# Will this change to a Trainium2 kernel pass its check?

The kernel runs 3 model parts in a row (f5, fnetb, gmlpl) on the 8 cores of one Trainium2 chip. It is written with Tile and Bass and kept as a source tree under src/, which a build step joins into one file. The check builds it, runs it in the instruction-level simulator with the race detector on, and compares the outputs with a reference. The source before the change passes.

## The change

~~~diff
--- a/src/common/exchange.py
+++ b/src/common/exchange.py
@@ -13,10 +13,11 @@
         buf = self.buffers[name]
         self.landed[name] = self.cc.wait_inc(self.sems[name], self.sent[name], acquire=[buf[:]], block_collective=first)
         return buf
-    def send(self, name, in_, pattern, **sizes):
-        self._send(name, [(self.buffers[name][:], in_, pattern)], "repeat", sizes)
-    def gather(self, name, in_, pattern, **sizes):
-        self.send(name, in_, pattern, **sizes)
+    def send(self, name, in_, pattern, rows=128):
+        buf = self.buffers[name]
+        self._send(name, [(buf[0:min(rows, buf.shape[0])], in_, pattern)], "repeat", {})
+    def gather(self, name, in_, pattern, rows=128):
+        self.send(name, in_, pattern, rows)
         return self.land(name)
     def send_packed(self, name, tile, n, w, sets=(0,), lo=0):
         buf, moves = self.buffers[name], []
@@ -26,9 +27,9 @@
                 a, b, at = max(lo, w * piece), min(hi, w * piece + w), n * piece + 32 * s
                 moves.append((buf[:, 2 * i:2 * i + 2, a - lo:b - lo], tile[at:at + 32, a - w * piece:b - w * piece], "R (p q) c -> S (R p) q c"))
         self._send(name, moves, "repeat", {"p": 16})
-    def gather_packed(self, name, *args):
+    def gather_packed(self, name, *args, first=False):
         self.send_packed(name, *args)
-        return self.land(name)
+        return self.land(name, first)
     def scatter(self, name, in_, first=False):
         flat = lambda t: t.rearrange("p a b -> p (a b)") if len(t.shape) == 3 else t
         self._send(name, [(flat(self.buffers[name][:]), flat(in_), "R (S p) f -> S (R p) f")], "rearrange", {})
--- a/src/common/ffn.py
+++ b/src/common/ffn.py
@@ -13,11 +13,15 @@
         self.xT = env.sb(f"{tag}_xT", [128, width // 128, 128])
         self.hid, self.hidT = env.sb(f"{tag}_hid", [128, hidden]), env.sb(f"{tag}_hidT", [128, hidden // 128, 128])
         self.turns, self.takers = 0, ("dve", "act")
-    def open_banks(self, up=True, down=True):
+    def open_up(self, bup):
+        env, n = self.env, len(self.banks) - 4
+        self.up_ps = [env.ps(f"{self.tag}_u{i}", self.banks[n + i]) for i in range(len(self.chunks))]
+        for ps, (at, size) in zip(self.up_ps, self.chunks):
+            packed.bias_first(self.nc, ps, self.G, size, self.H, bup, at)
+    def open_banks(self, down=True):
         env, tag, banks = self.env, self.tag, self.banks
         n = len(banks) - 4
         self.t_ps = [env.ps(f"{tag}_t{i}", banks[i], (128, 4, 128), BF) for i in range(n)]
-        self.up_ps = [env.ps(f"{tag}_u{i}", banks[n + i]) for i in range(len(self.chunks))] if up else []
         self.down_ps = env.ps(f"{tag}_d", banks[-1]) if down else None
         self.free = [None] * n
     def turn(self, s, src, blocks, out, tokens):
@@ -35,7 +39,7 @@
         mm = fill(self.env, busy, spare)
         if mm is not None and spare is not self.down_ps:
             s.ready(s.mark("pe", mm), spare)
-    def up(self, s, c, n_k, wup, bup, tokens):
+    def up(self, s, c, n_k, wup, tokens):
         at, size = self.chunks[c]
         s.need("pe", *tokens)
         mm = packed.rows_by_weight(self.nc, self.up_ps[c], self.G, size, self.H, pick(self.xT, self.G, self.W // 128), wup, n_k, at=at, opens=False)
@@ -46,16 +50,14 @@
         at, size = self.chunks[c]
         lo, cut, hi = at // 128, (at + size // 2) // 128, (at + size) // 128
         return [self.turn(s, self.hid, blocks, self.hidT, [token]) for blocks, token in zip((range(lo, cut), range(cut, hi)), (tokens[0], tokens[-1]))]
-    def ups(self, s, x, n_k, wup, bup, busy, spare):
+    def ups(self, s, x, n_k, wup, busy, spare):
         blocks = self.W // 128
         cut = (blocks + 1) // 2
-        for c, (at, size) in enumerate(self.chunks):
-            packed.bias_first(self.nc, self.up_ps[c], self.G, size, self.H, bup, at)
         ins = [self.turn(s, x, b, self.xT, []) for b in (range(0, cut), range(cut, blocks)) if len(b)]
         self.idle(s, busy, spare)
         gelu, outs = None, []
         for c in range(len(self.chunks)):
-            before, gelu = gelu, self.up(s, c, n_k, wup, bup, ins)
+            before, gelu = gelu, self.up(s, c, n_k, wup, ins)
             if c >= 1:
                 outs += self.turn_hidden(s, c - 1, before)
         s.ready(s.last("pe"), wup)
@@ -67,20 +69,20 @@
         s.need("pe", *turned)
         mm = packed.rows_by_weight(self.nc, self.down_ps, self.G, self.W, self.W, pick(self.hidT, self.G, self.H // 128), wdown, n_k, extra=extra, opens=False)
         s.mark("pe", mm)
-    def run(self, x, wup, bup, n_up, wdown, bdown, n_down, extra=None, busy=0):
+    def run(self, x, wup, n_up, wdown, bdown, n_down, extra=None, busy=0):
         self.open_banks()
-        tiles = [self.xT, self.hid, self.hidT, *self.t_ps, *self.up_ps, self.down_ps, x, bup, wdown, bdown, "ident", "zeros"]
+        tiles = [self.xT, self.hid, self.hidT, *self.t_ps, *self.up_ps, self.down_ps, x, wdown, bdown, "ident", "zeros"]
         with Section(self.env, self.tag, tiles) as s:
-            gelu, outs = self.ups(s, x, n_up, wup, bup, busy, self.down_ps)
+            gelu, outs = self.ups(s, x, n_up, wup, busy, self.down_ps)
             self.downs(s, gelu, outs, wdown, bdown, n_down, extra)
-    def run_in_two(self, x, wup, bup, n_up, wdown, bdown, n_down, busy=0):
+    def run_in_two(self, x, wup, n_up, wdown, bdown, n_down, busy=0):
         assert len(self.chunks) == 1
         self.open_banks(down=False)
         spare = self.env.ps("warm", BANK)
-        with Section(self.env, self.tag + "_up", [self.xT, self.hid, *self.t_ps, *self.up_ps, x, bup, "ident", "zeros"]) as s:
-            self.ups(s, x, n_up, wup, bup, busy, spare)
+        with Section(self.env, self.tag + "_up", [self.xT, self.hid, *self.t_ps, *self.up_ps, x, "ident", "zeros"]) as s:
+            self.ups(s, x, n_up, wup, busy, spare)
         yield
-        self.open_banks(up=False)
+        self.open_banks()
         self.takers, spare = ("act", "act"), self.env.ps("warm", BANK)
         with Section(self.env, self.tag + "_down", [self.hid, self.hidT, *self.t_ps, self.down_ps, wdown, bdown, "ident", "zeros"]) as s:
             self.downs(s, [None], [], wdown, bdown, n_down, busy=busy, spare=spare)
--- a/src/f5/block.py
+++ b/src/f5/block.py
@@ -29,6 +29,8 @@
     norm = norms.Norm(env, f"ln_{name}", group.G, W, C.EPS, banks["norm"])
     yield
     packed.rows_by_weight(nc, ps, group.G, W, W, lambda k: mixT[:, k, :], w["wo"], 8, opens=False)
+    core = ffn.Ffn(env, name, group.G, W, 2 * W, banks["ffn"])
+    core.open_up(w["bup"])
     yield
     nc.vector.tensor_tensor(tmp[:], ps[:, 0:W], mod["gate_a"][:], ALU.mult)
     nc.vector.tensor_tensor(x1[:], tmp[:], w[f"own_{name}"][:], ALU.add)
@@ -40,8 +42,7 @@
     h = env.sb(f"h_{name}", [128, W])
     norm.apply(x1[:], mod["scale"][:], mod["shift"][:], tmp[:], h[:])
     yield
-    core = ffn.Ffn(env, name, group.G, W, 2 * W, banks["ffn"])
-    weights = (w["wup"], w["bup"], 8, w["wdown"], w["bdown"], 16)
+    weights = (w["wup"], 8, w["wdown"], w["bdown"], 16)
     if group is C.LATE:
         core.run(h, *weights, busy=busy)
     else:
--- a/src/f5/config.py
+++ b/src/f5/config.py
@@ -21,7 +21,7 @@
 WUP = Blocks("wup", 8, HID, 1, "f5_mod", "f5_early")
 WDOWN = Blocks("wdown", 16, D, 4, "f5_front", "f5_early")
 WEIGHTS = [WO, WUP, WDOWN]
-BUFFERS = {"mod_rows": ([32, 512], F32), "mod_rest": ([32, 2, 512], F32), **{f"got{g}": ([128, 2, 128], BF) for g in range(3)},
+BUFFERS = {"mod_rows": ([32, 512], F32), "mod_rest": ([128, 2, 512], F32), **{f"got{g}": ([128, 2, 128], BF) for g in range(3)},
            **{f"y{g}_all": ([128, 2, 768], BF) for g in (2, 1)}}
 REST_BUFFERS = {"y_early_all": ([128, 2, 1024], BF), "y_late_end": ([128, 4, 256], BF)}
 PLAN = [
--- a/src/f5/layer.py
+++ b/src/f5/layer.py
@@ -23,6 +23,7 @@
     w = env.w
     q, k, v = heads
     qkv.fill(env, heads)
+    modulation.clear(env, ex)
     xT = [env.sb(f"xT{u}", [128, 8, 384]) for u in range(2)]
     stage, tables = front.run(env, xT), rope.tables(env, *w["rope"])
     sc = modulation.silu_column(env, w["cond"], lambda: next(stage))
@@ -114,7 +115,7 @@
     next(early)
     for which, name, bank in ((4, "scale", 5), (3, "shift", 6), (5, "gate_f", 3)):
         spread(C.EARLY, which, name, bank)
-    warm(env, 2, 2)
+    warm(env, 2)
     y_late = run_to_end(late)
     every = {s: ex.gather_packed(f"y{1 + s}_all", y_late, 64, 512, (s,)) for s in (1, 0)}
     for _ in range(2):
--- a/src/f5/modulation.py
+++ b/src/f5/modulation.py
@@ -53,6 +53,9 @@
     return mine
 def send(ex, mine):
     return ex.gather("mod_rows", mine[0:128:32, :], "R j c -> S (R j) c")
+def clear(env, ex):
+    for lo, hi in ((32, 64), (64, 128)):
+        env.nc.gpsimd.memset(ex["mod_rest"][lo:hi], 0.0)
 class Rest:
     def __init__(self, env, b):
         self.products = [Product(env, f"mod_ps_{i}", (4, 0)[i], which) for i, which in enumerate(REST)]
@@ -70,7 +73,7 @@
         for i, product in enumerate(self.products):
             high, low = pair(self.mine, i)
             env.nc.vector.tensor_tensor(low, product.ps[:], high, ALU.subtract)
-        return ex.gather("mod_rest", self.mine[0:128:32, :, :], "R j b c -> S (R j) b c")
+        return ex.gather("mod_rest", self.mine[0:128:32, :, :], "R j b c -> S (R j) b c", 32)
 def pair(tile, i):
     both = tile[:, i, :].bitcast(BF)
     return both[:, 0:512], both[:, 512:1024]
@@ -93,7 +96,7 @@
         for g in range(group.G):
             half, at = divmod(w * g, 512)
             j = 2 * REST[of].index(which) + half
-            mm = env.nc.tensor.matmul(ps[g * n:g * n + n, 0:w], env.consts.sum4[0:32, j:j + 1].to_broadcast([32, n]), part[:, at:at + w], start=i == 0, stop=i == 1)
+            mm = env.nc.tensor.matmul(ps[g * n:g * n + n, 0:w], env.consts.sum4[:, j:j + 1].to_broadcast([128, n]), part[:, at:at + w], start=i == 0, stop=i == 1)
     return mm
 def spread(env, rest, group, which, name, bank):
     ps, out = env.ps(f"{name}_ps_{group.name}", bank), env.fp(f"{name}_{group.name}", [128, group.W])
--- a/src/fnetb/ffn.py
+++ b/src/fnetb/ffn.py
@@ -4,7 +4,7 @@
 def run(env, ex, sub, g, x1, banks, aside=False, keep_warm=0, before=0):
     nc, w = env.nc, env.w
     tag = f"fn{sub}{g}"
-    every = ex.gather_packed(f"m{sub}_all{g}", x1, 64, C.W, (g,))
+    every = ex.gather_packed(f"m{sub}_all{g}", x1, 64, C.W, (g,), first=g == 1)
     yield
     block = split.block_in_steps if aside else split.block
     parts = yield from block(env, tag, every, w[f"wup{sub}"], w[f"bup_c{sub}"], w[f"wdown{sub}"], C.D, banks[0:4])
--- a/src/gmlpl/enter.py
+++ b/src/gmlpl/enter.py
@@ -12,7 +12,7 @@
         for g in range(4):
             left, right, lo, size = terms[g][i]
             env.nc.tensor.matmul(ps[32 * g:32 * g + 32, lo:lo + size], left, right, start=True, stop=True)
-    warm(env, 2)
+    warm(env, 1)
     norm = norms.Norm(env, "ln_in", 4, 256, C.EPS, 1, 3)
     norm.measure(ps[:, 0:256])
     norm.root()
--- a/src/gmlpl/spatial.py
+++ b/src/gmlpl/spatial.py
@@ -1,6 +1,6 @@
 from src.common import norms, packed
 from src.common.section import Section
-from src.common.warm import fill, warm
+from src.common.warm import fill
 from src.common.env import ACT, ALU, F32
 from src.gmlpl import config as C
 def begin(env, b, bside):
@@ -46,7 +46,6 @@
         nc.tensor.matmul(out[:, 0:C.T].rearrange("p (q t) -> p q t", q=2), k.ones[0:1, 0:128], bpos, start=True, stop=False)
         for q in range(2):
             nc.tensor.matmul(out[:, 0:C.T], b_s[:, 128 * c:128 * c + 128], wposT[:, q, :], start=False, stop=False)
-    warm(env, 4)
     mv = env.sb("side_mv", [128, 2, 2], F32)
     for q in range(2):
         nc.vector.bn_aggr(mv[:, q, :], ps[:, q, :, :].rearrange("p r s -> p (r s)"))
--- a/src/schedule.py
+++ b/src/schedule.py
@@ -29,7 +29,7 @@
                 fillers = (lambda: (next(early), fnetb_tables.affine(env, 0, "b", (4, 0)), warm(env, 3),
                                     fnetb_tables.affine(env, 1, "a", (2, 3)), warm(env, 7)), lambda: env.enter("f5_early"))
                 slot = lambda s: every[s // 2][:, s % 2, :]
-                warm(env, 6, 3)
+                warm(env, 3, 3)
                 begun = mixing.begin(env, 0, slot, every[1])
                 x, complete = fnetb.first(env, ex, slot, [every[1], every[0]], (late, 64, 512), begun, fillers)
                 early = run_to_end(early)
@@ -65,7 +65,6 @@
     next(gm)
     next(cold)
     folded.join("gate", w["gm_gate"][0])
-    warm(env, 4)
     next(hot)
     next(hot, None)
     f5.store_late(env, every, 0, ex.landed["h_all"])
~~~

## Review

The change touches the exchange buffers, the ffn PSUM banks, the f5 modulation rest product and the fnetb landing. Between which yields does src/f5/block.py open the norm, the wo product and the ffn?

~~~text
$ cat -n src/f5/block.py | sed -n '1,70p'
1	from src.common import ffn, norms, packed
2	from src.common.cores import own_rows
3	from src.common.env import ALU, BF
4	from src.common.warm import warm
5	from src.f5 import config as C
6	def load_rows(env, group):
7	    x = env.sb(f"x_{group.name}", [128, group.W])
8	    env.stream.load(x, own_rows(x, env.ins["f5_x"], group.first, group.n_sets, env.pid, group.G))
9	    return x
10	def turn_mix(env, group, g, got, mixT, bank):
11	    nc, ps = env.nc, env.ps(f"got_ps{g}_{group.name}", bank, (128, 2, 128), BF)
12	    for q in range(2):
13	        landed = nc.tensor.transpose(ps[:, q, :], got[:, q, :], env.consts.ident[:])
14	    out = mixT[:, :, 32 * g:32 * g + 32].rearrange("e r (p q) -> e q r p", q=2)
15	    (nc.scalar.copy if g or group is C.EARLY else nc.vector.tensor_copy)(out, ps[:].rearrange("e q (r p) -> e q r p", r=8))
16	    return landed
17	def run(env, group, got, mod, w, banks, before, busy, meanwhile):
18	    nc, n, W, name = env.nc, group.rows, group.W, group.name
19	    mixT = env.sb(f"mixT_{name}", [128, 8, n])
20	    for g, mine in enumerate(got):
21	        turn_mix(env, group, g, mine, mixT, banks["got"][g])
22	        if mine is not got[-1]:
23	            warm(env, 2, 3)
24	    ps = env.ps(f"o_ps_{name}", banks["out"])
25	    packed.bias_first(nc, ps, group.G, W, W, w["bo"])
26	    tmp, x1 = env.fp(f"tmp_{name}", [128, W]), env.fp(f"x1_{name}", [128, W])
27	    for tile in (tmp, x1):
28	        nc.vector.memset(tile[0:1, 0:1], 0.0)
29	    norm = norms.Norm(env, f"ln_{name}", group.G, W, C.EPS, banks["norm"])
30	    yield
31	    packed.rows_by_weight(nc, ps, group.G, W, W, lambda k: mixT[:, k, :], w["wo"], 8, opens=False)
32	    yield
33	    nc.vector.tensor_tensor(tmp[:], ps[:, 0:W], mod["gate_a"][:], ALU.mult)
34	    nc.vector.tensor_tensor(x1[:], tmp[:], w[f"own_{name}"][:], ALU.add)
35	    yield
36	    warm(env, before)
37	    norm.measure(x1[:])
38	    meanwhile()
39	    norm.root()
40	    h = env.sb(f"h_{name}", [128, W])
41	    norm.apply(x1[:], mod["scale"][:], mod["shift"][:], tmp[:], h[:])
42	    yield
43	    core = ffn.Ffn(env, name, group.G, W, 2 * W, banks["ffn"])
44	    weights = (w["wup"], w["bup"], 8, w["wdown"], w["bdown"], 16)
45	    if group is C.LATE:
46	        core.run(h, *weights, busy=busy)
47	    else:
48	        yield from core.run_in_two(h, *weights, busy)
49	    ps = core.down_ps
50	    yield
51	    nc.vector.tensor_tensor(tmp[:], ps[:, 0:W], mod["gate_f"][:], ALU.mult)
52	    y = env.sb(f"y_{name}", [128, W if group is C.LATE else C.D])
53	    nc.vector.tensor_tensor(y[:, 0:W], tmp[:], x1[:], ALU.add)
54	    return y
55	def store(env, sets, first, width, behind=None):
56	    for g, every in sets.items():
57	        rows = env.outs[0][256 * g:256 * g + 256, first:first + width].rearrange("(p q) c -> p q c", q=2)
58	        env.stream.store(rows, every, behind)
~~~

The shared ffn source is opened as well, since the change moves its bias matmuls. How do open_banks, ups and run_in_two allocate PSUM banks and declare tiles to the section?

~~~text
$ cat -n src/common/ffn.py | sed -n '1,80p'
1	from src.common import packed
2	from src.common.env import ACT, BF
3	from src.common.section import Section
4	from src.common.warm import BANK, fill
5	def pick(xT, groups, blocks):
6	    n = 128 // groups
7	    return lambda k: xT[:, k % blocks, n * (k // blocks):n * (k // blocks) + n]
8	class Ffn:
9	    def __init__(self, env, tag, groups, width, hidden, banks):
10	        self.env, self.nc, self.tag, self.G, self.W, self.H = env, env.nc, tag, groups, width, hidden
11	        self.chunks = [(at, min(512, hidden - at)) for at in range(0, hidden, 512)]
12	        self.banks = banks
13	        self.xT = env.sb(f"{tag}_xT", [128, width // 128, 128])
14	        self.hid, self.hidT = env.sb(f"{tag}_hid", [128, hidden]), env.sb(f"{tag}_hidT", [128, hidden // 128, 128])
15	        self.turns, self.takers = 0, ("dve", "act")
16	    def open_banks(self, up=True, down=True):
17	        env, tag, banks = self.env, self.tag, self.banks
18	        n = len(banks) - 4
19	        self.t_ps = [env.ps(f"{tag}_t{i}", banks[i], (128, 4, 128), BF) for i in range(n)]
20	        self.up_ps = [env.ps(f"{tag}_u{i}", banks[n + i]) for i in range(len(self.chunks))] if up else []
21	        self.down_ps = env.ps(f"{tag}_d", banks[-1]) if down else None
22	        self.free = [None] * n
23	    def turn(self, s, src, blocks, out, tokens):
24	        i, engine = self.turns % len(self.t_ps), self.takers[self.turns % 2]
25	        self.turns += 1
26	        ps = self.t_ps[i]
27	        s.need("pe", self.free[i], *tokens)
28	        for j in blocks:
29	            mm = self.nc.tensor.transpose(ps[:, j - blocks.start, :], src[:, 128 * j:128 * j + 128], self.env.consts.ident[:])
30	        s.need(engine, s.mark("pe", mm))
31	        copy = self.nc.scalar.copy if engine == "act" else self.nc.vector.tensor_copy
32	        self.free[i] = s.mark(engine, copy(out[:, blocks.start:blocks.stop, :], ps[:, 0:len(blocks), :]))
33	        return self.free[i]
34	    def idle(self, s, busy, spare):
35	        mm = fill(self.env, busy, spare)
36	        if mm is not None and spare is not self.down_ps:
37	            s.ready(s.mark("pe", mm), spare)
38	    def up(self, s, c, n_k, wup, bup, tokens):
39	        at, size = self.chunks[c]
40	        s.need("pe", *tokens)
41	        mm = packed.rows_by_weight(self.nc, self.up_ps[c], self.G, size, self.H, pick(self.xT, self.G, self.W // 128), wup, n_k, at=at, opens=False)
42	        s.need("act", s.mark("pe", mm))
43	        cuts = (0, size // 2, size) if c == len(self.chunks) - 1 else (0, size)
44	        return [s.mark("act", self.nc.scalar.activation(self.hid[:, at + a:at + b], self.up_ps[c][:, a:b], ACT.Gelu_apprx_tanh)) for a, b in zip(cuts, cuts[1:])]
45	    def turn_hidden(self, s, c, tokens):
46	        at, size = self.chunks[c]
47	        lo, cut, hi = at // 128, (at + size // 2) // 128, (at + size) // 128
48	        return [self.turn(s, self.hid, blocks, self.hidT, [token]) for blocks, token in zip((range(lo, cut), range(cut, hi)), (tokens[0], tokens[-1]))]
49	    def ups(self, s, x, n_k, wup, bup, busy, spare):
50	        blocks = self.W // 128
51	        cut = (blocks + 1) // 2
52	        for c, (at, size) in enumerate(self.chunks):
53	            packed.bias_first(self.nc, self.up_ps[c], self.G, size, self.H, bup, at)
54	        ins = [self.turn(s, x, b, self.xT, []) for b in (range(0, cut), range(cut, blocks)) if len(b)]
55	        self.idle(s, busy, spare)
56	        gelu, outs = None, []
57	        for c in range(len(self.chunks)):
58	            before, gelu = gelu, self.up(s, c, n_k, wup, bup, ins)
59	            if c >= 1:
60	                outs += self.turn_hidden(s, c - 1, before)
61	        s.ready(s.last("pe"), wup)
62	        return gelu, outs
63	    def downs(self, s, gelu, outs, wdown, bdown, n_k, extra=None, busy=0, spare=None):
64	        turned = outs + self.turn_hidden(s, len(self.chunks) - 1, gelu)
65	        packed.bias_first(self.nc, self.down_ps, self.G, self.W, self.W, bdown)
66	        self.idle(s, busy, spare)
67	        s.need("pe", *turned)
68	        mm = packed.rows_by_weight(self.nc, self.down_ps, self.G, self.W, self.W, pick(self.hidT, self.G, self.H // 128), wdown, n_k, extra=extra, opens=False)
69	        s.mark("pe", mm)
70	    def run(self, x, wup, bup, n_up, wdown, bdown, n_down, extra=None, busy=0):
71	        self.open_banks()
72	        tiles = [self.xT, self.hid, self.hidT, *self.t_ps, *self.up_ps, self.down_ps, x, bup, wdown, bdown, "ident", "zeros"]
73	        with Section(self.env, self.tag, tiles) as s:
74	            gelu, outs = self.ups(s, x, n_up, wup, bup, busy, self.down_ps)
75	            self.downs(s, gelu, outs, wdown, bdown, n_down, extra)
76	    def run_in_two(self, x, wup, bup, n_up, wdown, bdown, n_down, busy=0):
77	        assert len(self.chunks) == 1
78	        self.open_banks(down=False)
79	        spare = self.env.ps("warm", BANK)
80	        with Section(self.env, self.tag + "_up", [self.xT, self.hid, *self.t_ps, *self.up_ps, x, bup, "ident", "zeros"]) as s:
~~~

The f5 configuration holds the buffers and the placement plan. Which lifetimes does it give mod_rest and its neighbours?

~~~text
$ cat -n src/f5/config.py | sed -n '1,80p'
1	from src.common import ffn, norms
2	from src.common.cores import EIGHT
3	from src.common.env import BF, F32
4	from src.common.stream import Blocks
5	T, D, HID, HEADS, DH = 768, 1024, 2048, 2, 64
6	EPS = 1e-6
7	SHARDS = {
8	    "f5_cond": (None, EIGHT), "f5_w_mod": (EIGHT, None),
9	    "f5_w_q": (None, EIGHT), "f5_w_k": (None, EIGHT), "f5_w_v": (None, EIGHT),
10	    "f5_b_q": (EIGHT,), "f5_b_k": (EIGHT,), "f5_b_v": (EIGHT,),
11	}
12	class Group:
13	    def __init__(self, name, first, n_sets):
14	        self.name, self.first, self.n_sets = name, first, n_sets
15	        self.slots = 2 * n_sets
16	        self.rows = 32 * n_sets
17	        self.G = 128 // self.rows
18	        self.W = D // self.G
19	LATE, EARLY = Group("late", 1, 2), Group("early", 0, 1)
20	WO = Blocks("wo", 8, D, 4, "f5_mod", "f5_ffn")
21	WUP = Blocks("wup", 8, HID, 1, "f5_mod", "f5_early")
22	WDOWN = Blocks("wdown", 16, D, 4, "f5_front", "f5_early")
23	WEIGHTS = [WO, WUP, WDOWN]
24	BUFFERS = {"mod_rows": ([32, 512], F32), "mod_rest": ([32, 2, 512], F32), **{f"got{g}": ([128, 2, 128], BF) for g in range(3)},
25	           **{f"y{g}_all": ([128, 2, 768], BF) for g in (2, 1)}}
26	REST_BUFFERS = {"y_early_all": ([128, 2, 1024], BF), "y_late_end": ([128, 4, 256], BF)}
27	PLAN = [
28	    ("condr", 256, "start", "f5_front"), ("cond_t", 512, "start", "f5_front"), ("cond_s", 512, "start", "f5_front"),
29	    ("cond_c", 32, "start", "f5_qkv"), ("bmod", 2048, "start", "f5_qkv"), ("mod_mine", 2048, "start", "f5_front"),
30	    ("mod_mine_b", 4096, "f5_mod", "f5_qkv"), ("vT0", 768, "f5_qkv", "f5_att"), ("vT1", 768, "f5_qkv", "f5_att"), ("mod_rows", 2048, "start", "f5_qkv"), ("mod_rest", 4096, "start", "f5_ffn"),
31	    ("mod_c", 64, "f5_mod", "f5_qkv"), ("mod1", 32, "f5_mod", "f5_qkv"), ("mod0", 32, "f5_mod", "f5_qkv"),
32	    ("x_st0", 96, "start", "f5_qkv"), ("x_st1", 96, "start", "f5_qkv"), ("x_mv0", 32, "start", "f5_qkv"), ("x_mv1", 32, "start", "f5_qkv"),
33	    ("xhat0", 2048, "x0", "f5_mod"), ("xhat1", 2048, "x0", "f5_mod"), ("xT0", 6144, "x0", "f5_att"), ("xT1", 6144, "x0", "f5_att"),
34	    ("bqkv", 768, "start", "f5_qkv"), ("c_q", 32, "f5_mod", "f5_qkv"), ("c_k", 32, "f5_mod", "f5_qkv"), ("c_v", 32, "f5_mod", "f5_att"),
35	    ("cs", 768, "start", "f5_qkv"), ("csT", 1536, "f5_mod", "f5_qkv"), ("rope", 768, "f5_mod", "f5_qkv"),
36	    ("rope_f", 1536, "start", "f5_qkv"), ("cosT", 1536, "f5_mod", "f5_qkv"), ("sinT", 1536, "f5_mod", "f5_qkv"),
37	    ("rope_c0", 768, "f5_qkv", "f5_qkv"), ("rope_c1", 768, "f5_qkv", "f5_qkv"),
38	    ("rope_s0", 768, "f5_qkv", "f5_qkv"), ("rope_s1", 768, "f5_qkv", "f5_qkv"),
39	    *((f"q_a{_h}{_g}", 512, "x1", "f5_att") for _h in range(2) for _g in range(3)),
40	    ("k_a0", 1536, "x1", "f5_att"), ("k_a1", 1536, "x1", "f5_att"),
41	    ("v_a", 1568, "x1", "f5_att"), ("neg_m", 32, "f5_att", "f5_att"),
42	    ("p0", 9216, "f5_att", "f5_att"), ("p1", 9216, "f5_att", "f5_att"), ("rec", 64, "f5_att", "f5_att"), ("sent", 32, "f5_att", "f5_att"),
43	    ("y1_all", 3072, "start", "gm_in"), ("y2_all", 3072, "start", "gm_in"), ("y_late_end", 2048, "fn1_mix", "gm_in"), ("y_early_all", 4096, "fn1_mix", "gm_in"),
44	]
45	for _g, _b in ((LATE, "f5_ffn"), (EARLY, "f5_early")):
46	    _n, _w = _g.name, _g.W
47	    PLAN += [(f"gate_a_{_n}", 4 * _w, "f5_att", _b), (f"gate_f_{_n}", 4 * _w, "f5_att", _b), (f"scale_{_n}", 4 * _w, "f5_att", _b), (f"shift_{_n}", 4 * _w, "f5_att", _b), (f"x_{_n}", 2 * _w, "f5_qkv" if _g is LATE else "f5_sent", _b),
48	             (f"mixT_{_n}", 16 * _g.rows, "f5_out", "f5_out" if _g is LATE else "f5_ffn"), (f"tmp_{_n}", 4 * _w, "f5_out", _b),
49	             (f"x1_{_n}", 4 * _w, "f5_out", _b), (f"h_{_n}", 2 * _w, "f5_out", _b),
50	             (f"y_{_n}", 2 * _w if _g is LATE else 2 * D, "f5_ffn", "gm_in")]
51	    PLAN += norms.plan(f"ln_{_n}", _g.G, "f5_out", _b) + ffn.plan(_n, _w, 2 * _w, "f5_out", _b)
52	for _g in range(3):
53	    PLAN += [(f"mix{_g}", 512, "f5_att", "f5_out"), (f"got{_g}", 512, "start", "f5_out" if _g else "f5_ffn")]
54	PLAN += [(f"x{_i}", 2048, "start" if _i < 2 else "x0", "f5_mod") for _i in range(6)]
55	PLAN += [(f"wmod{_m}", 2048, "start" if _m < 2 else "x0", "f5_mod" if _m < 2 else "f5_qkv") for _m in range(6)]
56	PLAN += [(f"w{_n}", 2048, "x0", "f5_qkv") for _n in "kqv"] + [(f"w{_n}_m{_i}", 1024, "f5_qkv", "f5_att") for _n in "kqv" for _i in range(2)]
57	for _w in WEIGHTS:
58	    PLAN += _w.plan()
~~~

How does the run part of src/f5/layer.py issue the got rounds, late and early blocks, spreads and gathers?

~~~text
$ cat -n src/f5/layer.py | sed -n '81,150p'
81	def run(env, ex):
82	    w = env.w
83	    heads = qkv.open_heads(env)
84	    attention, rest = head(env, ex, heads)
85	    env.enter("f5_att")
86	    mixed = attention.run()
87	    env.nc.scalar.activation(env.sb("table", [1, 8])[:], env.consts.zeros[0:1, 0:8], ACT.Gelu_apprx_tanh)
88	    got = {g: ex.scatter(f"got{g}", mixed[g][:]) for g in (1, 2)}
89	    sent = env.sb("sent", [16, 8])
90	    env.stream.hold(env.nc.gpsimd.tensor_copy(sent[:], mixed[2][0:16, 0, 0:8]))
91	    env.enter("f5_sent")
92	    got[0] = ex.scatter("got0", mixed[0][:])
93	    gmlpl_tables.mask(env, w["gm_pos"][0])
94	    mod = {"late": {}, "early": {}}
95	    def spread(group, which, name, bank):
96	        mod[group.name][name] = modulation.spread(env, rest, group, which, name, bank)
97	    late = block.run(env, C.LATE, [got[1], got[2]], mod["late"], w, dict(got=(0, 1), out=2, norm=None, ffn=(4, 5, 6, 3, 3, 7)), 3, 1,
98	                     lambda: (spread(C.LATE, 5, "gate_f", 7), warm(env, 6, 2)))
99	    early = block.run(env, C.EARLY, [got[0]], mod["early"], w, dict(got=(3,), out=1, norm=0, ffn=(5, 6, 2, 2, 2, 3)), 0, 3, lambda: warm(env, 6))
100	    next(late)
101	    spread(C.LATE, 2, "gate_a", 3)
102	    next(late)
103	    env.enter("f5_out")
104	    spread(C.LATE, 4, "scale", 4)
105	    spread(C.LATE, 3, "shift", 5)
106	    next(late)
107	    next(late)
108	    env.enter("f5_norm")
109	    next(late)
110	    env.consts.finish(env, w["late consts"])
111	    env.enter("f5_ffn")
112	    next(early)
113	    spread(C.EARLY, 2, "gate_a", 4)
114	    next(early)
115	    for which, name, bank in ((4, "scale", 5), (3, "shift", 6), (5, "gate_f", 3)):
116	        spread(C.EARLY, which, name, bank)
117	    warm(env, 2, 2)
118	    y_late = run_to_end(late)
119	    every = {s: ex.gather_packed(f"y{1 + s}_all", y_late, 64, 512, (s,)) for s in (1, 0)}
120	    for _ in range(2):
121	        next(early)
122	    w["ct"] = fnetb_tables.token_tables(env, w["ct_rows"])
123	    for sub in range(2):
124	        fnetb_tables.columns(env, sub, 1 + sub)
125	    fnetb_tables.affine(env, 0, "a", (4, 5))
126	    w["pos"] = gmlpl_tables.token_weights(env, *w["gm_pos"])
127	    return every, y_late, early
128	def send_late_end(ex, y_late):
129	    ex.gather_packed("y_late_end", y_late, 64, 512, (0, 1), 768)
130	def early_rows(env, y_early):
131	    norms.spread(env.nc, y_early, 4, (1, 2, 3))
132	def send_early(ex, y_early):
133	    ex.gather_packed("y_early_all", y_early, 32, 1024)
134	def store_late(env, every, s, behind=None):
135	    block.store(env, {1 + s: every[s][:]}, 0, 768, behind)
136	def store_rest(env, ex):
137	    block.store(env, {1 + s: ex["y_late_end"][:, 2 * s:2 * s + 2, :] for s in (0, 1)}, 768, 256)
138	    block.store(env, {0: ex["y_early_all"][:]}, 0, 1024)
~~~

The schedule ties the layers and rounds together. In which order does it run f5, fnetb and gmlpl, and which rounds enclose them?

~~~text
$ cat -n src/schedule.py | sed -n '1,80p'
1	from src.common import consts
2	from src.common.arena import Arena
3	from src.common.env import Env
4	from src.common.exchange import round_of
5	from src.common.order import run as run_to_end
6	from src.common.stream import Stream
7	from src.common.warm import warm
8	from src.f5 import config as f5_config, layer as f5
9	from src.fnetb import config as fnetb_config, layer as fnetb, mixing, tables as fnetb_tables
10	from src.gmlpl import config as gmlpl_config, layer as gmlpl, tables as gmlpl_tables
11	STAGES = ["start", "x0", "x1", "f5_mod", "f5_front", "f5_qkv", "f5_att", "f5_sent", "f5_out", "f5_norm", "f5_ffn",
12	          "fn0_mix", "fn0_ffn", "fn0_rest", "f5_early", "fn1_mix", "fn1_ffn", "fn1_early", "gm_in", "gm_mix", "gm_out", "end"]
13	LIMIT = 212800
14	def run(tc, ins, outs):
15	    plan = consts.PLAN + f5_config.PLAN + fnetb_config.PLAN + gmlpl_config.PLAN
16	    with tc.sbuf_pool(name="sbuf", bufs=1) as sbuf, tc.psum_pool(name="psum", bufs=1) as psum:
17	        env = Env(tc, ins, outs, Arena(sbuf, psum, plan, STAGES, LIMIT))
18	        env.stream = Stream(env)
19	        biases, norms = {**f5.BIASES, **fnetb.BIASES, **gmlpl.BIASES}, {**fnetb.NORM_ROWS, **gmlpl.NORM_ROWS}
20	        rows = [("f5_mod", name, lambda env, n=name: env.stream.row(n, env.ins[biases[n]])) for name in biases]
21	        rows += [("f5_qkv", f"row_{name}", lambda env, n=name: env.stream.row(n, env.ins[norms[n]])) for name in norms]
22	        late = [("f5_front", "late consts", lambda env: env.consts.late(env))]
23	        env.loads = f5.HEAD + f5.loads(rows, gmlpl.EARLY_LOADS) + late + fnetb.LOADS + gmlpl.LOADS + fnetb.LAST_LOADS
24	        with tc.manual_schedule():
25	            with round_of(env, {**f5_config.BUFFERS, **fnetb_config.FIRST_BUFFERS}) as ex:
26	                env.consts = consts.Consts(env, lambda: env.enter("start"))
27	                env.enter("x0")
28	                every, late, early = f5.run(env, ex)
29	                fillers = (lambda: (next(early), fnetb_tables.affine(env, 0, "b", (4, 0)), warm(env, 3),
30	                                    fnetb_tables.affine(env, 1, "a", (2, 3)), warm(env, 7)), lambda: env.enter("f5_early"))
31	                slot = lambda s: every[s // 2][:, s % 2, :]
32	                warm(env, 6, 3)
33	                begun = mixing.begin(env, 0, slot, every[1])
34	                x, complete = fnetb.first(env, ex, slot, [every[1], every[0]], (late, 64, 512), begun, fillers)
35	                early = run_to_end(early)
36	                begun, landed = mixing.begin(env, 1, x[0], x[1][0]), ex.landed["x1_all1"]
37	                complete()
38	                warm(env, 6)
39	            with round_of(env, {**f5_config.REST_BUFFERS, **fnetb_config.LAST_BUFFERS, **gmlpl_config.BUFFERS}) as ex:
40	                fnetb.resume(env, landed, "fn1_mix")
41	                tail(env, ex, mixing.run(env, 1, *x, begun), every, late, early)
42	def tail(env, ex, x1, every, late, early):
43	    env.enter("fn1_ffn")
44	    folded, w = gmlpl_tables.Folded(env, 1), env.w
45	    w["folded"] = folded
46	    hot, cold = fnetb.last(env, ex, 1, x1, (0, 1, 2, 3, 4)), fnetb.last(env, ex, 0, x1, (5, 6, 0, 1, 5))
47	    next(hot)
48	    next(cold)
49	    f5.early_rows(env, early)
50	    fnetb.resume(env, ex.landed["m1_all1"], "fn1_early")
51	    warm(env, 4)
52	    fnetb_tables.affine(env, 1, "b", (3, 4))
53	    gmlpl_tables.norms(env, (5, 6))
54	    folded.scale("side", w["gm_side"][0])
55	    folded.join("side", w["gm_side"][0])
56	    folded.side_bias(*w["gm_side"], 3)
57	    warm(env, 8)
58	    next(hot)
59	    next(cold)
60	    f5.send_early(ex, early)
61	    fnetb.resume(env, ex.landed["m1_got1q0"], "gm_in")
62	    folded.scale("gate", w["gm_gate"][0], by_act=True)
63	    y1 = next(hot)
64	    gm = gmlpl.run(env, ex, y1, cold)
65	    next(gm)
66	    next(cold)
67	    folded.join("gate", w["gm_gate"][0])
68	    warm(env, 4)
69	    next(hot)
70	    next(hot, None)
71	    f5.store_late(env, every, 0, ex.landed["h_all"])
72	    next(gm)
73	    folded.gate_bias(*w["gm_gate"], 7)
74	    next(cold)
75	    next(gm)
76	    f5.store_late(env, every, 1, ex.landed["side_got"])
77	    next(cold)
78	    next(gm)
79	    f5.send_late_end(ex, late)
80	    next(cold, None)
~~~

Named hazards: bank 2 and bank 3 held open longer, mod_rest growing to 128 partitions. Layer lines 122 to 126 run table builders with bank arguments 1, 2, 4 and 5 after the early block has opened bank 2; which PSUM bank does each function of fnetb/tables.py take?

~~~text
$ cat -n src/fnetb/tables.py | sed -n '1,80p'
1	from src.common.cores import own_rows
2	from src.common.env import BF
3	from src.common.stream import column, spread_row
4	from src.fnetb import config as C
5	def load_token_rows(env):
6	    out = []
7	    for name, key in (("ct_rows", "fnetb_cos_t"), ("st_rows", "fnetb_sin_t")):
8	        rows = env.sb(name, [64, C.T])
9	        env.stream.load(rows, own_rows(rows, env.ins[key], 0, 2, env.pid))
10	        out.append(rows)
11	    return out
12	def token_tables(env, loaded):
13	    nc = env.nc
14	    ct = env.sb("ct", [128, 4, 2, 64])
15	    ps = env.ps("ct_ps", 7, (128, 4, 2, 64), BF)
16	    for half, rows in enumerate(loaded):
17	        for s in range(4):
18	            first = 256 * (s // 2) + s % 2
19	            nc.tensor.transpose(ps[:, s, half, :], rows[:, first:first + 255:2], env.consts.ident[0:64, 0:64])
20	    nc.scalar.copy(ct[:, :, 0, :], ps[:, :, 0, :])
21	    nc.scalar.mul(ct[:, :, 1, :], ps[:, :, 1, :], -1.0)
22	    return ct
23	def affine(env, sub, norm, banks):
24	    for kind, bank in zip("gb", banks):
25	        env.w[f"{kind}{norm}{sub}"] = spread_row(env, f"{kind}_{norm}{sub}", env.w[f"row_{kind}{norm}{sub}"], {"a": 2, "b": 4}[norm], bank)
26	def columns(env, sub, bank):
27	    env.w[f"bup_c{sub}"] = column(env, f"bup_c{sub}", env.w[f"bup{sub}"], bank)
~~~

The bank argument of every PSUM allocation matters for the longer lives of banks 2, 3 and 6. Where over src does env.ps take a bank, and with which one?

~~~text
$ grep -rnE '\.ps\(|BANK|\.bank\(' src
src/gmlpl/tables.py:21:    ps = env.ps("wpos_ps", 6, (128, 2, 2, 128), BF)
src/gmlpl/tables.py:33:        self.env, self.nc, ps = env, env.nc, env.ps("gm_cols", bank, (128, 2, 8))
src/gmlpl/tables.py:54:        ps = self.env.ps("side_b_ps", bank, (1, C.MINE))
src/gmlpl/tables.py:62:        ps = self.env.ps("gate_b_ps", bank, (128, 3))
src/gmlpl/leave.py:13:    banks = [env.ps(f"y2_ps{i}", 3 + i) for i in range(2)]
src/gmlpl/enter.py:9:    ps = env.ps("in_ps", 0)
src/gmlpl/spatial.py:32:        ps, i = b.bank(s)
src/gmlpl/spatial.py:42:    ps = env.ps("side_back", 6, (128, 2, 8, 6))
src/gmlpl/spatial.py:44:    mixed = [env.ps(f"mixed_ps{c}", 3 + c) for c in range(3)]
src/common/warm.py:1:BANK = 7
src/common/warm.py:2:def warm(env, n, bank=BANK):
src/common/warm.py:4:        fill(env, n, env.ps("warm", bank))
src/common/arena.py:4:BANK = 2048
src/common/arena.py:54:        return self.psum.tile(list(shape), dtype, name=name, offset=first * BANK)
src/common/split.py:12:        self.ps = [self.env.ps(f"{self.tag}_ps{i}", bank) for i, bank in enumerate(self.banks[:n])]
src/common/split.py:24:            ps, i = self.bank(s)
src/common/split.py:39:            ps, i = self.bank(s)
src/common/split.py:52:                ps, i = self.bank(s)
src/common/stream.py:82:    t, ps, n = env.sb(name, [128, width]), env.ps(f"{name}_ps", bank), 128 // groups
src/common/stream.py:88:    t, ps = env.sb(name, [128, 3], F32), env.ps(f"{name}_ps", bank)
src/common/env.py:23:        return self.arena.bank(name, bank, shape, dtype)
src/common/ffn.py:4:from src.common.warm import BANK, fill
src/common/ffn.py:19:        self.t_ps = [env.ps(f"{tag}_t{i}", banks[i], (128, 4, 128), BF) for i in range(n)]
src/common/ffn.py:20:        self.up_ps = [env.ps(f"{tag}_u{i}", banks[n + i]) for i in range(len(self.chunks))] if up else []
src/common/ffn.py:21:        self.down_ps = env.ps(f"{tag}_d", banks[-1]) if down else None
src/common/ffn.py:79:        spare = self.env.ps("warm", BANK)
src/common/ffn.py:84:        self.takers, spare = ("act", "act"), self.env.ps("warm", BANK)
src/common/norms.py:26:        ps = self.env.ps(f"{self.tag}_ps", self.bank, (128, 6 * self.G + 6))
src/fnetb/mixing.py:7:    ps, ct, uT = [env.ps(f"u_ps{sub}{i}", i, (128, 3, 128)) for i in range(2)], env.w["ct"], env.sb(f"uT{sub}", [128, 6, 128])
src/fnetb/mixing.py:19:    out, ready = env.ps(f"y_ps{sub}", 2), []
src/fnetb/tables.py:15:    ps = env.ps("ct_ps", 7, (128, 4, 2, 64), BF)
src/fnetb/ffn.py:13:    ps = env.ps(f"{tag}_down", banks[4])
src/f5/front.py:21:    ps = env.ps("x_t", 2 + i % 2, (128, 8, 128), BF)
src/f5/rope.py:22:    ps = env.ps("cs_t", 5, (64, 6, 128), BF)
src/f5/rope.py:32:            ps = env.ps(f"cs_{i}{u}", (5, 6, 7, 5)[2 * i + u])
src/f5/block.py:11:    nc, ps = env.nc, env.ps(f"got_ps{g}_{group.name}", bank, (128, 2, 128), BF)
src/f5/block.py:24:    ps = env.ps(f"o_ps_{name}", banks["out"])
src/f5/attention.py:17:        self.s_ps = [env.ps(f"s_ps{i}", 2 * i, (128, 2, 512)) for i in range(2)]
src/f5/attention.py:79:        self.e_ps = [env.ps(f"e_ps{i}", 4 + i, (128, 2, 256)) for i in range(2)]
src/f5/attention.py:80:        self.m_ps, self.o_ps = env.ps("m_ps", 6, (1, 2, 128)), env.ps("o_ps", 7)
(48 lines in all)
~~~

Layer line 99 gives the early block up bank 2, and lines 123 to 124 give columns(sub 1) bank 2 after it would be opened; mixing.py line 19 also takes bank 2. Arena line 54 passes offsets to psum.tile. Does the documentation describe what happens when a tile at an explicit offset covers an older tile that is used again?

~~~text
$ grep -rnE 'offset.*(tile|overlap)|overlap|releas|unwritten' docs
(library or docs, not printed)
~~~

The column helper is a writer that may land on bank 2. Which instructions and columns does column in common/stream.py write in its PSUM tile?

~~~text
$ cat -n src/common/stream.py | sed -n '55,100p'
55	    def __init__(self, name, n_k, width, step, first, last):
56	        self.name, self.n_k, self.width, self.step, self.last = name, n_k, width, step, last
57	        n = n_k // step
58	        self.first = [first] * n if isinstance(first, str) else first
59	        self.tiles = [None] * n
60	    def plan(self):
61	        return [(f"{self.name}.{i}", 2 * self.step * self.width, first, self.last) for i, first in enumerate(self.first)]
62	    def entries(self, key, engine=None):
63	        stages = list(dict.fromkeys(self.first))
64	        return [(stage, self.name, lambda env, stage=stage: self.load(env, env.ins[key], stage, engine)) for stage in stages]
65	    def some(self, key, tiles, stage=None, run=None):
66	        return stage or self.first[tiles[0]], self.name, lambda env: self.load(env, env.ins[key], tiles=tiles, run=run)
67	    def load(self, env, src, stage=None, engine=None, tiles=None, run=None):
68	        for i, first in enumerate(self.first):
69	            if i in tiles if tiles else stage in (None, first):
70	                lo, tile = 128 * self.step * i, env.sb(f"{self.name}.{i}", [128, self.step, self.width])
71	                rows = src[lo:lo + 128 * self.step, :].rearrange("(k p) n -> p k n", p=128)
72	                pieces, cut = [(tile[:], rows)], run or (RUN if 2 * self.width > RUN else None)
73	                if cut:
74	                    pieces = [(tile[:, k, :], rows[:, k, :]) for k in range(self.step)]
75	                env.stream.load(tile, pieces, engine and getattr(env.nc, engine), cut)
76	                self.tiles[i] = tile
77	        return self
78	    def __call__(self, k, col, width):
79	        return self.tiles[k // self.step][:, k % self.step, col:col + width]
80	def spread_row(env, name, row, groups, bank):
81	    width = row.view.shape[1] // groups
82	    t, ps, n = env.sb(name, [128, width]), env.ps(f"{name}_ps", bank), 128 // groups
83	    for g in range(groups):
84	        env.nc.tensor.matmul(ps[n * g:n * g + n, 0:width], row.ones(n), row(width * g, width), start=True, stop=True)
85	    env.nc.scalar.copy(t[:], ps[:, 0:width])
86	    return t
87	def column(env, name, row, bank):
88	    t, ps = env.sb(name, [128, 3], F32), env.ps(f"{name}_ps", bank)
89	    for c in range(3):
90	        env.nc.tensor.matmul(ps[:, c:c + 1], row(128 * c, 128), row.ones(1), start=True, stop=True)
91	    env.nc.scalar.copy(t[:], ps[:, 0:3])
92	    return t
~~~

Stream lines 88 to 90 write columns 0 to 2 of bank 2 with start=True for sub 1, after the early bias of bank 2 would be issued. The search pointed to docs/trainium-docs/programming-models/02-tile.md lines 48 to 71. Does that page refuse the later use of a covered tile?

~~~text
$ cat -n docs/trainium-docs/programming-models/02-tile.md | sed -n '44,72p'
(library or docs, not printed)
~~~

The same order needs the fnetb side. At which point of fnetb.first does the filler step the early block, relative to y_ps0 on bank 2?

~~~text
$ cat -n src/fnetb/layer.py | sed -n '1,45p'
1	from src.common.order import run as run_to_end
2	from src.fnetb import config as C, ffn, mixing, tables
3	BIASES = {"bup0": "fnetb_b_m0up", "bdown0": "fnetb_b_m0down", "bup1": "fnetb_b_m1up", "bdown1": "fnetb_b_m1down"}
4	NORM_ROWS = {f"{kind}{norm}{sub}": f"fnetb_{kind}_{norm}{sub}" for sub in range(2) for norm in "ab" for kind in "gb"}
5	LOADS = [
6	    C.COS_D.some("fnetb_cos_d", (0,)), C.SIN_D.some("fnetb_sin_d", (0,)), ("f5_out", "ct_rows", tables.load_token_rows),
7	    C.COS_D.some("fnetb_cos_d", (1,)), C.SIN_D.some("fnetb_sin_d", (1,)),
8	    *C.WUP[0].entries("fnetb_w_m0up"), *C.WDOWN[0].entries("fnetb_w_m0down"), *C.WUP[1].entries("fnetb_w_m1up"),
9	]
10	LAST_LOADS = C.WDOWN[1].entries("fnetb_w_m1down")
11	def resume(env, landed, stage):
12	    env.stream.hold(landed)
13	    env.enter(stage)
14	def first(env, ex, every, tiles, own, begun, meanwhile):
15	    resume(env, ex.landed["y2_all"], "fn0_mix")
16	    x1 = mixing.run(env, 0, every, tiles, own, begun)
17	    env.enter("fn0_ffn")
18	    env.x_next = env.sb("x_next", [64, C.D])
19	    one, two = ffn.run(env, ex, 0, 1, x1, (0, 3, 2, 1, 4), keep_warm=7, before=2), ffn.run(env, ex, 0, 0, x1, (5, 6, 0, 1, 5), keep_warm=5, before=2)
20	    next(one)
21	    next(two)
22	    meanwhile[0]()
23	    resume(env, ex.landed["m0_all1"], "fn0_rest")
24	    for stage in (one, two):
25	        next(stage)
26	    got = {1: next(one), 0: next(two)}
27	    meanwhile[1]()
28	    return (lambda s: got[s // 2][:, s % 2, :], list(got.values()), (env.x_next, 64, C.D)), lambda: [run_to_end(stage) for stage in (one, two)]
29	def last(env, ex, g, x1, banks):
30	    return ffn.run(env, ex, 1, g, x1, banks, aside=g == 0, keep_warm=5 * g, before=2 * g)
31	def end(stage):
32	    run_to_end(stage)
33	def store_set(env, ex, g):
34	    ffn.store(env, ex, g)
~~~

The values of the summing matrix in partitions 32 to 127 decide what the wider product reads. How does common/consts.py fill sum4 and sum4_f?

~~~text
$ cat -n src/common/consts.py | sed -n '1,70p'
1	import numpy as np
2	from concourse import mybir
3	from src.common.env import ALU, F32
4	from src.common.stream import BIAS_BYTES
5	COLS = {"same4": (0, 128), "apart4": (128, 24)}
6	WIDTH = 152
7	PLAN = [
8	    ("eye", 512, "start", "end"), ("picks", 4 * WIDTH, "start", "end"), ("eighth", 32, "start", "f5_qkv"), ("sum4", 32, "start", "f5_ffn"), ("sum4_f", 32, "start", "f5_ffn"), ("ident", 256, "start", "end"), ("ones", 1024, "start", "end"),
9	    ("ones_f", 64, "start", "end"), ("zeros", 1024, "start", "end"), ("minus_half", 32, "start", "end"),
10	    ("fold_f", 256, "f5_front", "f5_ffn"), ("fold", 128, "f5_front", "end"), *((name, size, "start", "end") for name, size in BIAS_BYTES.items()),
11	]
12	def picks():
13	    p = np.arange(128)
14	    m = np.zeros((128, WIDTH), np.float32)
15	    m[:, 0:128] = p[:, None] % 32 == p[None, :] % 32
16	    m[:, 128:152] = np.repeat(p[:, None] // 32 == np.arange(4)[None, :], 6, axis=1)
17	    return m
18	class Consts:
19	    def __init__(self, env, urgent):
20	        nc = env.nc
21	        urgent()
22	        self.ident_f = env.fp("eye", [128, 128])
23	        nc.gpsimd.memset(self.ident_f[:], 1.0)
24	        nc.gpsimd.affine_select(self.ident_f[:], self.ident_f[:], [[-1, 128]], ALU.is_equal, 0.0, base=0, channel_multiplier=1)
25	        self.zeros = env.sb("zeros", [128, 512])
26	        nc.vector.memset(self.zeros[:], 0.0)
27	        env.bias = {name: env.sb(name, [65, size // 2]) for name, size in BIAS_BYTES.items()}
28	        self.table = nc.inline_tensor(picks(), name="picks")
29	        self.picks = env.fp("picks", [128, WIDTH])
30	        cut = {name: self.picks[:, lo:lo + width] for name, (lo, width) in COLS.items()}
31	        self.same_row, self.apart = cut["same4"], cut["apart4"].rearrange("p (g s) -> p g s", s=6)
32	        self.ones = env.sb("ones", [128, 512])
33	        nc.vector.memset(self.ones[:], 1.0)
34	        self.ones_f = env.sb("ones_f", [1, 16], F32)
35	        nc.vector.memset(self.ones_f[:], 1.0)
36	        self.minus_half = env.sb("minus_half", [128, 8], F32)
37	        nc.vector.memset(self.minus_half[:], -0.5)
38	        self.ident, self.eighth = env.sb("ident", [128, 128]), env.sb("eighth", [6, 6])
39	        self.sum4 = env.sb("sum4", [128, 4])
40	    def load_picks(self, env):
41	        env.stream.load(self.picks, [(self.picks[:], self.table[:, :])])
42	    def cast(self, env):
43	        env.nc.scalar.copy(self.ident[:], self.ident_f[:])
44	        env.nc.scalar.mul(self.eighth[:], self.ident_f[0:6, 0:6], 0.125)
45	    def pick(self, env):
46	        full = env.fp("sum4_f", [128, 4])
47	        env.nc.vector.tensor_reduce(full[:], self.ident_f[:].rearrange("p (r j) -> p j r", j=4), mybir.AxisListType.X, ALU.add)
48	        env.nc.vector.tensor_copy(self.sum4[:], full[:])
49	    def late(self, env):
50	        m = np.zeros((128, 2, 32), np.float32)
51	        for p in range(16):
52	            for q in range(2):
53	                m[p::16, q, 2 * p + q] = 1.0
54	        full = env.sb("fold_f", [128, 64], F32)
55	        env.stream.load(full, [(full[:], env.nc.inline_tensor(m.reshape(128, 64), name="fold_picks")[:, :])])
56	        self.fold = env.sb("fold", [128, 2, 32])
57	        return full
58	    def finish(self, env, full):
59	        env.nc.gpsimd.tensor_copy(self.fold[:].rearrange("p q m -> p (q m)"), full[:])
~~~

The lines of common/consts.py showed sum4 filled on 128 partitions; the fnetb lines showed the early block stepped only at line 22, after mixing.run at line 16; the Tile page says a covering tile waits for the last use of the covered one. Does the build order bank 2 at all?

## Verdict

1. The change issues the up biases in block.run's second step and allocates their PSUM tiles there.
2. Before, early_u0 was allocated and used inside the step run by the filler, fnetb/layer.py line 22, after mixing had finished with bank 2.
3. Now f5/layer.py line 114 opens early_u0. The early banks are (5,6,2,2,2,3); n is 6-4=2, and its width 256 and hidden 512 give one chunk, so it takes banks[2]=2.
4. Before its matmuls at the filler, layer.py lines 123-124 call columns with bank 1+1=2 (stream.py lines 88-90 write there), and mixing.py line 19 takes bank 2 for y_ps0.
5. Tile lets offsets overlap, but the first write of the covering tile waits for the last use of the earlier one. That use, the Gelu read of early_u0, follows the up matmuls, which stand behind the column matmuls on PE under manual_schedule. This is a cycle, and it weighs most.
6. The late tiles take banks 6 and 3 from line 102 to 109; the spreads between use 4, 5 and 7, and warm uses 2 and 7, so they are closed.
7. mod_rest keeps 4096 bytes per partition, sum4 is filled on 128 partitions and clear sets partitions 32 to 127 of mod_rest to 0, so placement and values are closed.
8. The bank 2 cycle decides.

Forecast: deadlock.

## The check

~~~text
tile_stack_f5_fnetb_gmlpl.py: 34 modules, 1787 lines
E   concourse.bass_interp.DeadlockException: Deadlock detected!
E   Tile bup_c1_ps_1517 (needed by I-1518, InstMatmult from src/common/stream.py:90) is waiting for a slot of tag 'offset=4096 bytes=2048 bufs=1 align_bytes=32' of pool 'psum' (bufs=1); all of that tag's slots are held by early_u0_1428.
E   If the tiles on a line above must be live at the same time, raise bufs= for their tag or give some of them another tag.
E   If tiles on the same bytes must be live at the same time, give one of them other bytes, for example with offset= or a larger ring window.
Core 0 deadlocked waiting for tile slot bup_c1_ps_1517 (space=PSUM, bytes=262144, tag=Some("offset=4096 bytes=2048 bufs=1 align_bytes=32_psum_98")) in I-1518
(cores stuck: [0]; every core's waits and its program are in check.log)
1 failed
~~~

## Finding the cause

The check named the cycle: bup_c1_ps waits for the bank of early_u0, at offset 4096, which is bank 2. A free bank is needed from the open at f5/layer.py line 115 to the early up step. Which bank does a Norm use when none is given, as for ln_late?

~~~text
$ cat -n src/common/norms.py | sed -n '1,70p'
1	from src.common.env import ALU
2	from src.common.warm import warm
3	class Norm:
4	    def __init__(self, env, tag, groups, width, eps, bank=None, keep_warm=0, before=0):
5	        self.env, self.nc, self.tag, self.G, self.bank = env, env.nc, tag, groups, bank
6	        self.before, self.behind = before, keep_warm
7	        self.apart = env.fp(f"{tag}_ap", [128, groups + 1, 6])
8	        floor(env.nc, self.apart[:, groups, :], eps * width * (groups if bank is None else 1))
9	    def measure(self, src):
10	        nc, k, apart = self.nc, self.env.consts, self.apart
11	        if self.bank is None:
12	            nc.vector.bn_stats(apart[:, 0, :], src)
13	            have = 1
14	            for n in (64, 32)[:self.G // 2]:
15	                for at in range(0, 128, n):
16	                    other = at ^ n
17	                    nc.vector.tensor_copy(apart[at:at + n, have:2 * have, :], apart[other:other + n, 0:have, :])
18	                have *= 2
19	            warm(self.env, self.before + self.behind)
20	            self.all = apart[:].rearrange("p g s -> p (g s)")
21	            return
22	        own = self.env.fp(f"{self.tag}_st", [128, 1, 6])
23	        nc.vector.bn_stats(own[:, 0, :], src)
24	        nc.vector.tensor_tensor(apart[:, 0:self.G, :], k.apart, own[:].to_broadcast([128, self.G, 6]), ALU.mult)
25	        warm(self.env, self.before)
26	        ps = self.env.ps(f"{self.tag}_ps", self.bank, (128, 6 * self.G + 6))
27	        nc.tensor.matmul(ps[:], k.same_row, apart[:].rearrange("p g s -> p (g s)"), start=True, stop=True)
28	        warm(self.env, self.behind)
29	        self.all = ps[:]
30	    def root(self):
31	        self.mv = self.env.fp(f"{self.tag}_mv", [128, 2])
32	        self.nc.vector.bn_aggr(self.mv[:], self.all)
33	        rstd(self.env, self.mv[:, 1:2])
34	    def center(self, out, src):
35	        self.nc.vector.tensor_scalar(out, src, self.mv[:, 0:1], self.mv[:, 1:2], ALU.subtract, ALU.mult)
36	    def apply(self, src, gain, bias, tmp, out):
37	        self.nc.vector.scalar_tensor_tensor(tmp, src, self.mv[:, 0:1], gain, ALU.subtract, ALU.mult)
38	        self.nc.vector.scalar_tensor_tensor(out, tmp, self.mv[:, 1:2], bias, ALU.mult, ALU.add)
39	def spread(nc, rows, groups, act=(2,)):
40	    n, w = 128 // groups, rows.shape[1] // groups
41	    for g in range(1, groups):
42	        copy = nc.scalar.copy if g in act else nc.vector.tensor_copy
43	        copy(rows[0:n, w * g:w * g + w], rows[n * g:n * g + n, 0:w])
44	def floor(nc, slot, eps):
45	    nc.vector.memset(slot, 0.0)
46	    nc.vector.memset(slot[:, 2:3], eps)
47	def rstd(env, var):
48	    env.nc.gpsimd.tensor_tensor(var, var, env.consts.minus_half[0:var.shape[0], 0:var.shape[1]], ALU.pow)
49	def plan(tag, groups, first, last):
50	    return [(f"{tag}_st", 32, first, last), (f"{tag}_ap", 24 * groups + 24, first, last), (f"{tag}_mv", 32, first, last)]
~~~

Which table functions and PSUM allocations do the gmlpl tables hold, and with which banks?

~~~text
$ grep -rnE '^def |^    def |env\.ps\(|spread_row|column\(|warm\(' src/gmlpl/tables.py
3:from src.common.stream import spread_row
5:def input_weights(env, w, row, first):
8:def output_weights(env):
10:def load_token_weights(env):
16:def mask(env, w):
19:def token_weights(env, w, b):
21:    ps = env.ps("wpos_ps", 6, (128, 2, 2, 128), BF)
28:def norms(env, banks):
30:        env.w[name] = spread_row(env, name, env.w[f"row_{name}"], 1, bank)
32:    def __init__(self, env, bank):
33:        self.env, self.nc, ps = env, env.nc, env.ps("gm_cols", bank, (128, 2, 8))
42:    def scale(self, name, w, by_act=False):
49:    def join(self, name, w):
53:    def side_bias(self, w, row, bank):
54:        ps = self.env.ps("side_b_ps", bank, (1, C.MINE))
61:    def gate_bias(self, w, row, bank):
62:        ps = self.env.ps("gate_b_ps", bank, (128, 3))
~~~

The warm calls also take banks and were changed. Where over src/f5, src/fnetb, src/common and src/schedule.py is warm or fill called with a bank other than 7?

~~~text
$ grep -rnE 'warm\(|fill\(|open_up|affine\(' src
src/gmlpl/enter.py:15:    warm(env, 1)
src/gmlpl/spatial.py:33:        fill(env, 1, ps)
src/schedule.py:29:                fillers = (lambda: (next(early), fnetb_tables.affine(env, 0, "b", (4, 0)), warm(env, 3),
src/schedule.py:30:                                    fnetb_tables.affine(env, 1, "a", (2, 3)), warm(env, 7)), lambda: env.enter("f5_early"))
src/schedule.py:32:                warm(env, 3, 3)
src/schedule.py:38:                warm(env, 6)
src/schedule.py:51:    warm(env, 4)
src/schedule.py:52:    fnetb_tables.affine(env, 1, "b", (3, 4))
src/schedule.py:57:    warm(env, 8)
src/schedule.py:84:    warm(env, 11)
src/common/warm.py:2:def warm(env, n, bank=BANK):
src/common/warm.py:4:        fill(env, n, env.ps("warm", bank))
src/common/warm.py:5:def fill(env, n, ps):
src/common/ffn.py:16:    def open_up(self, bup):
src/common/ffn.py:39:        mm = fill(self.env, busy, spare)
src/common/norms.py:19:            warm(self.env, self.before + self.behind)
src/common/norms.py:25:        warm(self.env, self.before)
src/common/norms.py:28:        warm(self.env, self.behind)
src/fnetb/tables.py:23:def affine(env, sub, norm, banks):
src/f5/layer.py:25:    qkv.fill(env, heads)
src/f5/layer.py:39:    warm(env, 2, 6)
src/f5/layer.py:41:    warm(env, 3, 6)
src/f5/layer.py:43:    warm(env, 2, 6)
src/f5/layer.py:46:    warm(env, 2, 6)
src/f5/layer.py:48:    warm(env, 3, 6)
src/f5/layer.py:50:    warm(env, 2, 6)
src/f5/layer.py:52:    warm(env, 2, 6)
src/f5/layer.py:56:    warm(env, 3, 6)
src/f5/layer.py:99:                     lambda: (spread(C.LATE, 5, "gate_f", 7), warm(env, 6, 2)))
src/f5/layer.py:100:    early = block.run(env, C.EARLY, [got[0]], mod["early"], w, dict(got=(3,), out=1, norm=0, ffn=(5, 6, 2, 2, 2, 3)), 0, 3, lambda: warm(env, 6))
src/f5/layer.py:118:    warm(env, 2)
src/f5/layer.py:126:    fnetb_tables.affine(env, 0, "a", (4, 5))
src/f5/block.py:23:            warm(env, 2, 3)
src/f5/block.py:33:    core.open_up(w["bup"])
src/f5/block.py:38:    warm(env, before)
src/f5/attention.py:108:                    mm = fill(self.env, BUSY[unit], self.s_ps[1][:, 0, :])
src/f5/qkv.py:25:def fill(env, heads):
~~~

The norm lines showed that a Norm without a bank takes no PSUM itself, and the early norm takes bank 0. The gmlpl line 21 takes bank 6. Bank 4 has one taker between the open and the up step, affine at layer.py line 126. Does moving the early up to bank 4 and that table to bank 3 let the build order all tiles?

Tile's scheduler stops at the build: bup_c1_ps, needed by the matmul at stream.py line 90, waits for the slot at offset 4096, which is bank 2, held by early_u0. The change's open_up call in f5/block.py line 33 writes the up bias in the second step of the early block, f5/layer.py line 115. Later in the same function columns(env, 1, 2) takes bank 2, and mixing.py line 19 takes it for y_ps0. The tile early_u0 has its last use in the up step, which the filler of schedule.py line 29 runs after both. Manual order keeps that use behind the column matmul, so each waits for the other. The early up needs a bank that has no taker over this stretch. Bank 4 has one, the first table of affine at line 126.

~~~diff
--- a/src/f5/layer.py
+++ b/src/f5/layer.py
@@ -97,7 +97,7 @@
         mod[group.name][name] = modulation.spread(env, rest, group, which, name, bank)
     late = block.run(env, C.LATE, [got[1], got[2]], mod["late"], w, dict(got=(0, 1), out=2, norm=None, ffn=(4, 5, 6, 3, 3, 7)), 3, 1,
                      lambda: (spread(C.LATE, 5, "gate_f", 7), warm(env, 6, 2)))
-    early = block.run(env, C.EARLY, [got[0]], mod["early"], w, dict(got=(3,), out=1, norm=0, ffn=(5, 6, 2, 2, 2, 3)), 0, 3, lambda: warm(env, 6))
+    early = block.run(env, C.EARLY, [got[0]], mod["early"], w, dict(got=(3,), out=1, norm=0, ffn=(5, 6, 4, 4, 4, 3)), 0, 3, lambda: warm(env, 6))
     next(late)
     spread(C.LATE, 2, "gate_a", 3)
     next(late)
@@ -123,7 +123,7 @@
     w["ct"] = fnetb_tables.token_tables(env, w["ct_rows"])
     for sub in range(2):
         fnetb_tables.columns(env, sub, 1 + sub)
-    fnetb_tables.affine(env, 0, "a", (4, 5))
+    fnetb_tables.affine(env, 0, "a", (3, 5))
     w["pos"] = gmlpl_tables.token_weights(env, *w["gm_pos"])
     return every, y_late, early
 def send_late_end(ex, y_late):
~~~

The cycle on bank 2 goes away and the build likely finishes. The run likely passes; what remains open is the new block_collective waits on m0_all1 and m1_all1 and the order of the memset of mod_rest before its PE reads.

~~~text
tile_stack_f5_fnetb_gmlpl.py: 34 modules, 1787 lines
Relative error of output 0 in the simulator: 2.362e-03
Relative error of output 1 in the simulator: 4.553e-03
Relative error of output 2 in the simulator: 6.138e-03
1 passed
~~~

The fix was run again with one part left out at a time (lines of the changed kernel):
- src/f5/layer.py:100: needed; without it: E   concourse.bass_interp.DeadlockException: Deadlock detected!
- src/f5/layer.py:126: needed; without it: E   concourse.bass_interp.DeadlockException: Deadlock detected!

## Why

The change makes src/f5/block.py call open_up in the block's second step, so the early block writes its up bias to early_u0 on bank 2 before src/f5/layer.py calls columns, whose bup_c1_ps takes bank 2. The up step with the Gelu read comes later, in the filler of src/schedule.py. Under manual_schedule bup_c1_ps waits for early_u0, whose last use stands behind it; Tile's scheduler stopped at the build and named both tiles. With early_u0 on bank 4 and the first affine table on bank 3 the check passed; leaving out either edit gave a deadlock again. Whether y_ps0, also on bank 2, would block by itself was not isolated. In these runs the build deadlocked where another tile was first written on early_u0's bank between its bias and its Gelu read, and held where none was.

Read before the verdict: src/f5/block.py:1-70, src/common/ffn.py:1-80, src/f5/config.py:1-80, src/f5/layer.py:81-150, src/schedule.py:1-80, src/fnetb/tables.py:1-80, src/common/stream.py:55-100, docs/trainium-docs/programming-models/02-tile.md:44-72, src/fnetb/layer.py:1-45, src/common/consts.py:1-70.
